# Will this change to a Trainium2 kernel pass its check?

The kernel runs 3 model parts in a row (swinl, vae, smol135) on the 8 cores of one Trainium2 chip. It is written with Tile and Bass and kept as a source tree under src/, which a build step joins into one file. The check builds it, runs it in the instruction-level simulator with the race detector on, and compares the outputs with a reference. The source before the change passes.

## The change

~~~diff
--- a/src/common/exchange.py
+++ b/src/common/exchange.py
@@ -22,17 +22,16 @@
                 cc.remote_dma(theirs[g][:], t[:, 1 - r % 2, :], remote_sem=cc.sems[g], **route(arm, r ^ 1))
         for g, t in enumerate(theirs):
             cc.wait_inc(cc.sems[g], 16, acquire=[t[:]])
-def scatter(m, xs, x, pieces, stats, every, mine):
+def scatter(m, xs, x, pieces, every, mine):
     with m.tc.collective(replica_groups=EIGHT, shared_outs=[xs[:], every[:]], sems=2, alternate_barrier_sems=True) as cc:
+        inc = cc.remote_dma_broadcast_einops(every[:], mine, remote_sem=cc.sems[1], repeat="R p f -> S p R f")
         for arm, r in arms(m):
             for peer, a, b, n, engines in pieces[r]:
                 cc.remote_dma(xs[:, b : b + n, :], x[:, a : a + n, :], remote_sem=cc.sems[0], **route(arm, peer, engines))
             if not pieces[r]:
                 cc.wait_entry_barrier(synchronizes=[xs[:]])
-        stats()
-        inc = cc.remote_dma_broadcast_einops(every[:], mine, remote_sem=cc.sems[1], repeat="R p f -> S p R f")
+        cc.wait_inc(cc.sems[1], inc, acquire=[every[:]])
         cc.wait_inc(cc.sems[0], 16, acquire=[xs[:]])
-        cc.wait_inc(cc.sems[1], inc, acquire=[every[:]])
 def collect(m, there, slot, mine):
     with m.tc.collective(replica_groups=EIGHT, shared_outs=[there[:]], sems=1, alternate_barrier_sems=True) as cc:
         for arm, r in arms(m):
--- a/src/common/pipes.py
+++ b/src/common/pipes.py
@@ -19,4 +19,7 @@
         i = m.nc.tensor.transpose(out=ps[:, 128 * n : 128 * n + 128], in_=block, identity=m.c.eye)
     i.then_inc(l.pe, 1)
     return ps[:, 0 : 128 * len(blocks)]
+def warm(m, bank, n):
+    for _ in range(n):
+        m.nc.tensor.matmul(m.bank[bank][:, 0:256], lhsT=m.c.eye, rhs=m.c.tab16[:], start=True, stop=True, skip_group_check=True)
 
--- a/src/schedule.py
+++ b/src/schedule.py
@@ -26,11 +26,11 @@
         swinl_front.run(m)
         exchange.swap(m, s.mixr, s.mix)
         swinl_back.run(m)
-        exchange.scatter(m, v.xs, s.xl, swinl_plan.pieces(), lambda: swinl_back.stats(m), v.st1, s.st1[:].rearrange("p k c s -> p (k c s)"))
+        exchange.scatter(m, v.xs, s.xl, swinl_plan.pieces(), v.st1, s.st1[:].rearrange("p k c s -> p (k c s)"))
         swinl_back.rows(m)
-        decode_prep.run(m)
         vae_blocks.first(m)
         exchange.gather(m, v.st2, v.st2l[:], "R p f -> S p R f")
+        decode_prep.run(m)
         vae_blocks.second(m)
         exchange.gather(m, v.st3, v.st3l[:], "R p f -> S p R f")
         vae_attn.normed(m)
--- a/src/swinl/back.py
+++ b/src/swinl/back.py
@@ -1,4 +1,4 @@
-from src.common import consts, stream
+from src.common import consts, pipes, stream
 from src.common.order import whole
 from src.swinl import ln2, mlp, oproj, out, plan
 from src.vae import plan as vae_plan
@@ -6,6 +6,7 @@
     s, l = m.s, m.lanes[1]
     done = {}
     with m.tc.tile_critical(name="swinl_back", done=done):
+        pipes.warm(m, 4, 24)
         consts.columns(m, l, 1, 7)
         m.nc.vector.wait_ge(l.pe, 1)
         consts.evacuate(m, l, 1, 7)
@@ -18,15 +19,12 @@
         mlp.run(m, l, pe=7, act=7, dve=15)
         m.nc.scalar.preload_act_table_set("sqrt_and_others")
         out.residual_out(m, l, pe=31, act=31, dve=23)
+        out.stats(m, l, act=32, dve=26)
         done |= stream.finished(m.rings[1], loads)
         done[l.act, 32] = whole([s.xl])
         done[l.act, 34] = whole([m.c.vec[1], m.c.eps, s.mv2, s.h2, s.rs2, s.nb2, s.h2t, s.hid, s.xr, *m.bank])
-        done[l.dve, 26] = whole([m.c.vec[1], *s.mix, s.mixo, s.st2, s.mv2, s.rs2, s.nb2, s.h2, s.h2t, s.x1, s.xl, *m.bank])
+        done[l.dve, 27] = whole([m.c.vec[1], *s.mix, s.mixo, s.st2, s.mv2, s.rs2, s.nb2, s.h2, s.h2t, s.x1, s.xl, s.st1, *m.bank])
         done[l.pe, 33] = whole([m.c.rows[1], m.c.tab16, m.c.ones, s.xo, s.bo, s.mixo, *s.mixr, s.wo, s.h2, s.h2t, *s.wup, *s.wdn, s.hid, s.x1, *m.bank])
-def stats(m):
-    s, l = m.s, m.lanes[2]
-    with m.tc.tile_critical(name="swinl_stats", done={(l.dve, 1): whole([s.xl, s.st1])}):
-        out.stats(m, l)
 def rows(m):
     s, l = m.s, m.lanes[0]
     with m.tc.tile_critical(name="swinl_rows", done={(l.pe, 2): whole([s.xl, s.xr, m.c.tab16, *m.bank[:2]]), (l.dve, 1): whole([s.yo, m.bank[0]]), (l.act, 1): whole([s.yo, m.bank[1]])}):
--- a/src/swinl/out.py
+++ b/src/swinl/out.py
@@ -11,10 +11,13 @@
         else:
             S.wait_ge(l.pe, pe + 2)
             S.activation(out=out, in_=ps, func=IDENT, bias=b).then_inc(l.act, 1)
-def stats(m, l):
+def stats(m, l, act, dve):
+    V = m.nc.vector
+    V.wait_ge(l.act, act)
+    V.wait_ge(l.dve, dve)
     for k in range(4):
         for c, (a, b) in enumerate(((0, 128), (128, 160))):
-            i = m.nc.vector.bn_stats(out=m.s.st1[:, k, c, :], in_=m.s.xl[:, a:b, k])
+            i = V.bn_stats(out=m.s.st1[:, k, c, :], in_=m.s.xl[:, a:b, k])
     i.then_inc(l.dve, 1)
 def rows(m, l):
     s, V, S, P = m.s, m.nc.vector, m.nc.scalar, m.nc.tensor
--- a/src/vae/blocks.py
+++ b/src/vae/blocks.py
@@ -62,6 +62,7 @@
         V.tensor_tensor(out=v.mv[:, :, 1], in0=v.mv[:, :, 1], in1=v.d[:], op=ALU.add).then_inc(l.dve, 1)
         norms.group_scale(m, l, 4, v.mv[:].rearrange("p k c -> p (k c)"), m.c.group, "vae_g_r1", "vae_b_r1", pe=4, act=2, dve=6)
         S.preload_act_table_set("silu_and_others")
+        pipes.warm(m, 5, 16)
         activate(m, l, v.s1, lambda k: v.xs[:, :, k], 2, act=3, dve=13)
         pipes.conv(m, l, FIRST, v.wc1, v.s1, WIDE - 2, dve=14)
         S.preload_act_table_set("sqrt_and_others")
@@ -70,9 +71,9 @@
             i = V.bn_stats(out=v.st2l[:, 6 * k : 6 * k + 6], in_=m.bank[FIRST[k]][:, 1 : 1 + N])
         i.then_inc(l.dve, 1)
         done |= stream.finished(m.rings[0], rows + loads)
-        done[l.act, 7] = whole([v.wkt, v.s1, v.sd, v.sc, v.sh, v.d, v.xs, m.c.eps, *m.bank[:5]])
-        done[l.dve, 18] = whole([v.st2l, v.wkt, v.tmp, v.st1, v.mv, v.d, v.sd, v.sc, v.sh, v.s1, m.c.vec[1], m.c.edge, *m.bank[:5]])
-        done[l.pe, 9] = whole([v.wk, v.ct, v.wc1, v.mv, v.s1, m.c.tab16, m.c.tab32, m.c.ones, *m.bank[:5]])
+        done[l.act, 7] = whole([v.wkt, v.s1, v.sd, v.sc, v.sh, v.d, v.xs, m.c.eps, *m.bank[:6]])
+        done[l.dve, 18] = whole([v.st2l, v.wkt, v.tmp, v.st1, v.mv, v.d, v.sd, v.sc, v.sh, v.s1, m.c.vec[1], m.c.edge, *m.bank[:6]])
+        done[l.pe, 9] = whole([v.wk, v.ct, v.wc1, v.mv, v.s1, m.c.tab16, m.c.tab32, m.c.ones, *m.bank[:6]])
 def second(m):
     v, l, V, S, P = m.v, m.lanes[0], m.nc.vector, m.nc.scalar, m.nc.tensor
     done = {}
@@ -90,6 +91,7 @@
                 average(m, l, v.st2, dve=0)
                 norms.group_scale(m, l, 4, v.mv[:].rearrange("p k c -> p (k c)"), m.c.group16, "vae_g_r2", "vae_b_r2", pe=0, act=0, dve=3)
         S.preload_act_table_set("silu_and_others")
+        pipes.warm(m, 4, 16)
         activate(m, l, v.s2, lambda k: m.bank[FIRST[k]][:, 0 : WIDE - 2], 1, act=1, dve=10)
         pipes.conv(m, l, SECOND, v.wc2, v.s2, N, dve=11)
         S.preload_act_table_set("sqrt_and_others")
~~~

## Review

The question here is in what order the stages and collectives stand around scatter, gather and decode_prep in src/schedule.py.

~~~text
$ cat -n src/schedule.py | sed -n '1,56p'
1	from contextlib import ExitStack
2	from concourse import mybir
3	from src.common import arena, consts, exchange, order, stream
4	from src.common.api import BF16, ds
5	from src.smol135 import attn as decode_attn
6	from src.smol135 import mlp as decode_mlp
7	from src.smol135 import prep as decode_prep
8	from src.swinl import back as swinl_back
9	from src.swinl import front as swinl_front
10	from src.swinl import plan as swinl_plan
11	from src.vae import attn as vae_attn
12	from src.vae import blocks as vae_blocks
13	class Machine:
14	    pass
15	def run(tc, ins, outs):
16	    with ExitStack() as stack:
17	        m = Machine()
18	        m.tc, m.nc, m.ins, m.outs = tc, tc.nc, ins, outs
19	        arena.draw(m, stack)
20	        m.lanes = [order.lanes(m, n) for n in "abc"]
21	        m.rings = stream.rings(m)
22	        consts.place(m)
23	        nc, s, v = m.nc, m.s, m.v
24	        m.y0, m.y1 = nc.dram_tensor("y0_all", [1280, 768], BF16), nc.dram_tensor("y1_all", [768, 512], BF16)
25	        nc.gpsimd.memset(v.xs[:], 0.0)
26	        swinl_front.run(m)
27	        exchange.swap(m, s.mixr, s.mix)
28	        swinl_back.run(m)
29	        exchange.scatter(m, v.xs, s.xl, swinl_plan.pieces(), lambda: swinl_back.stats(m), v.st1, s.st1[:].rearrange("p k c s -> p (k c s)"))
30	        swinl_back.rows(m)
31	        decode_prep.run(m)
32	        vae_blocks.first(m)
33	        exchange.gather(m, v.st2, v.st2l[:], "R p f -> S p R f")
34	        vae_blocks.second(m)
35	        exchange.gather(m, v.st3, v.st3l[:], "R p f -> S p R f")
36	        vae_attn.normed(m)
37	        exchange.gather(m, v.ht[:].rearrange("p k (r t) -> p k r t", r=8), v.h[:], "R p k t -> S p k R t")
38	        vae_attn.queries(m)
39	        vae_attn.attend(m)
40	        exchange.gather(m, m.d.every, v.tail[:], "R p f -> S p R f")
41	        vae_attn.rows(m)
42	        exchange.collect(m, m.y0, lambda r: m.y0[160 * r : 160 * r + 160, :].rearrange("(s p) d -> p s d", p=80), s.yo[:80])
43	        exchange.collect(m, m.y1, lambda r: m.y1[96 * r : 96 * r + 96, :], v.yo[:96, :])
44	        store(m, 0, m.y0, s.yo[:80], lambda t: t[0:160, :].rearrange("(s p) d -> p s d", p=80), 160)
45	        store(m, 1, m.y1, v.yo[:96, :], lambda t: t[0:96, :], 96)
46	        decode_attn.run(m)
47	        exchange.gather(m, m.d.x1all, m.d.x1[:].rearrange("p f b -> p (f b)"), "R p f -> S p R f")
48	        decode_mlp.share(m)
49	        exchange.gather(m, m.d.parts, m.d.part[:], "R p f -> S p R f")
50	        decode_mlp.total(m)
51	        nc.sync.dma_start(out=outs[2][:, :], in_=m.d.yo[:16, 0:576])
52	def store(m, n, there, mine, own, first):
53	    for arm in m.tc.SwitchCoreId([mybir.EngineType.SP], n=exchange.ARMS):
54	        if arm.logical % 8 == 0:
55	            m.nc.sync.dma_start(out=own(m.outs[n]), in_=mine)
56	            m.nc.sync.dma_start(out=m.outs[n][first:, :], in_=there[first:, :])
~~~

Open hazards are the banks given to warm, the st1 wait before broadcasting, done counts, and decode_prep moved past gather. Which banks do FIRST and SECOND hold?

~~~text
$ cat -n src/vae/blocks.py | sed -n '1,80p'
1	from src.common import norms, pipes, stream
2	from src.common.api import ALU, COPY, IDENT, SILU, XY
3	from src.common.order import whole
4	from src.smol135 import keys
5	from src.smol135 import plan as decode_plan
6	from src.vae import plan
7	from src.vae.config import HALO, N, TILES, WIDE
8	FIRST, SECOND = (0, 1, 2, 3), (5, 6, 7, 4)
9	def average(m, l, every, dve):
10	    v, V = m.v, m.nc.vector
11	    part = lambda c: every[:].rearrange("p r (k c) -> p (r k) c", c=6).rearrange("p n (h c) -> p n h c", c=3)[:, :, :, c]
12	    m2 = v.m2[:].rearrange("p (n h) -> p n h", h=2)
13	    V.tensor_tensor(out=m2, in0=part(1), in1=part(1), op=ALU.mult).then_inc(l.dve, 1)
14	    V.wait_ge(l.dve, dve + 1)
15	    V.scalar_tensor_tensor(out=part(2), in0=part(2), scalar=2.0 / N, in1=m2, op0=ALU.mult, op1=ALU.add).then_inc(l.dve, 1)
16	    V.wait_ge(l.dve, dve + 2)
17	    pairs = every[:].rearrange("p r (k h c) -> p k c r h", k=TILES, c=3)[:, :, 1:3]
18	    V.tensor_reduce(out=v.mv[:], in_=pairs, axis=XY, op=ALU.add).then_inc(l.dve, 1)
19	def activate(m, l, t, src, n, act, dve):
20	    v, V, S, w = m.v, m.nc.vector, m.nc.scalar, t.shape[2]
21	    S.wait_ge(l.dve, dve)
22	    for k in range(TILES):
23	        S.activation(out=t[:, k, :], in_=src(k), func=SILU, scale=v.sc[:, k : k + 1], bias=v.sh[:, k : k + 1]).then_inc(l.act, 1)
24	        V.wait_ge(l.act, act + k + 1)
25	        for a, side in ((0, 0), (w - n, 1)):
26	            i = V.tensor_scalar(out=t[:, k, a : a + n], in0=t[:, k, a : a + n], scalar1=m.c.edge[:, side : side + 1], scalar2=None, op0=ALU.mult)
27	        i.then_inc(l.dve, 1)
28	def fold_keys(m, l):
29	    v, V, S = m.v, m.nc.vector, m.nc.scalar
30	    for e in range(4):
31	        ps = pipes.flips(m, l, e, [v.wk[:, c, 128 * e : 128 * e + 128] for c in range(4)])
32	        if e % 2 == 0:
33	            V.wait_ge(l.pe, e + 1)
34	            V.tensor_copy(v.wkt[:, e, :], ps).then_inc(l.dve, 1)
35	        else:
36	            S.wait_ge(l.pe, e + 1)
37	            S.activation(out=v.wkt[:, e, :], in_=ps, func=COPY).then_inc(l.act, 1)
38	def first(m):
39	    v, l, V, S, P = m.v, m.lanes[1], m.nc.vector, m.nc.scalar, m.nc.tensor
40	    done = {}
41	    with m.tc.tile_critical(name="vae_first", done=done):
42	        rows = plan.biases(m)
43	        stream.send(m, m.rings[0], rows)
44	        loads = decode_plan.cache(m, "k", 0) + decode_plan.cache(m, "k", 1)
45	        m.nc.sync.wait_ge(l.dve, 4)
46	        stream.send(m, m.rings[0], loads, len(rows))
47	        fold_keys(m, l)
48	        P.wait_ge(l.dve, 2)
49	        P.wait_ge(l.act, 2)
50	        stream.landed(P, m.rings[0], 0, 1)
51	        for o in range(TILES):
52	            P.matmul(m.bank[FIRST[o]][:, 0 : WIDE - 2], lhsT=v.ct[0:2, 128 * o : 128 * o + 128], rhs=m.c.ones[0:2, 0 : WIDE - 2], start=True, stop=False)
53	        V.tensor_copy(v.tmp[:, :, 0:48].rearrange("p k (r s) -> p k r s", r=4), v.st1[:, 0:4, :].rearrange("p r (k s) -> p k r s", k=4))
54	        V.tensor_copy(v.tmp[:, :, 48:54], v.st1[:, 4, :].rearrange("p (k s) -> p k s", k=4)[:, :, 0:6]).then_inc(l.dve, 1)
55	        V.wait_ge(l.dve, 3)
56	        for k in range(TILES):
57	            i = V.bn_aggr(out=v.mv[:, k, :], in_=v.tmp[:, k, :])
58	        i.then_inc(l.dve, 1)
59	        V.wait_ge(l.dve, 4)
60	        V.tensor_tensor(out=v.d[:], in0=v.mv[:, :, 0], in1=v.mv[:, :, 0], op=ALU.mult).then_inc(l.dve, 1)
61	        V.wait_ge(l.dve, 5)
62	        V.tensor_tensor(out=v.mv[:, :, 1], in0=v.mv[:, :, 1], in1=v.d[:], op=ALU.add).then_inc(l.dve, 1)
63	        norms.group_scale(m, l, 4, v.mv[:].rearrange("p k c -> p (k c)"), m.c.group, "vae_g_r1", "vae_b_r1", pe=4, act=2, dve=6)
64	        S.preload_act_table_set("silu_and_others")
65	        activate(m, l, v.s1, lambda k: v.xs[:, :, k], 2, act=3, dve=13)
66	        pipes.conv(m, l, FIRST, v.wc1, v.s1, WIDE - 2, dve=14)
67	        S.preload_act_table_set("sqrt_and_others")
68	        for k in range(TILES):
69	            V.wait_ge(l.pe, 6 + k)
70	            i = V.bn_stats(out=v.st2l[:, 6 * k : 6 * k + 6], in_=m.bank[FIRST[k]][:, 1 : 1 + N])
71	        i.then_inc(l.dve, 1)
72	        done |= stream.finished(m.rings[0], rows + loads)
73	        done[l.act, 7] = whole([v.wkt, v.s1, v.sd, v.sc, v.sh, v.d, v.xs, m.c.eps, *m.bank[:5]])
74	        done[l.dve, 18] = whole([v.st2l, v.wkt, v.tmp, v.st1, v.mv, v.d, v.sd, v.sc, v.sh, v.s1, m.c.vec[1], m.c.edge, *m.bank[:5]])
75	        done[l.pe, 9] = whole([v.wk, v.ct, v.wc1, v.mv, v.s1, m.c.tab16, m.c.tab32, m.c.ones, *m.bank[:5]])
76	def second(m):
77	    v, l, V, S, P = m.v, m.lanes[0], m.nc.vector, m.nc.scalar, m.nc.tensor
78	    done = {}
79	    with m.tc.tile_critical(name="vae_second", done=done):
80	        loads = decode_plan.cache(m, "v", 0) + decode_plan.cache(m, "v", 1)
~~~

FIRST is banks 0 to 3 and SECOND is 5, 6, 7 and 4, so the warm calls on bank 5 in first and bank 4 in second must not meet a live sum. What do lines 81 to 110 do with banks 4 to 7, before and after the insertion point in second?

~~~text
$ cat -n src/vae/blocks.py | sed -n '80,110p'
80	        loads = decode_plan.cache(m, "v", 0) + decode_plan.cache(m, "v", 1)
81	        m.nc.sync.wait_ge(l.dve, 1)
82	        stream.send(m, m.rings[1], loads)
83	        for o in range(TILES):
84	            ps = m.bank[SECOND[o]][:, 0:N]
85	            if o == 3:
86	                P.wait_ge(l.dve, 6)
87	            P.matmul(ps, lhsT=v.b2[0:1, 128 * o : 128 * o + 128], rhs=m.c.ones[0:1, 0:N], start=True, stop=False)
88	            P.matmul(ps, lhsT=m.c.eye, rhs=v.xs[:, HALO : HALO + N, o], start=False, stop=False)
89	            if o == 2:
90	                average(m, l, v.st2, dve=0)
91	                norms.group_scale(m, l, 4, v.mv[:].rearrange("p k c -> p (k c)"), m.c.group16, "vae_g_r2", "vae_b_r2", pe=0, act=0, dve=3)
92	        S.preload_act_table_set("silu_and_others")
93	        activate(m, l, v.s2, lambda k: m.bank[FIRST[k]][:, 0 : WIDE - 2], 1, act=1, dve=10)
94	        pipes.conv(m, l, SECOND, v.wc2, v.s2, N, dve=11)
95	        S.preload_act_table_set("sqrt_and_others")
96	        for k in range(TILES):
97	            V.wait_ge(l.pe, 2 + k)
98	            V.bn_stats(out=v.st3l[:, 6 * k : 6 * k + 6], in_=m.bank[SECOND[k]][:, 0:N]).then_inc(l.dve, 1)
99	            S.wait_ge(l.dve, 15 + k)
100	            S.activation(out=v.xin[:, k, :], in_=m.bank[SECOND[k]][:, 0:N], func=IDENT).then_inc(l.act, 1)
101	        P.wait_ge(l.act, 5)
102	        for j, banks in ((0, (0, 1)), (1, (2, 3)), (2, (5, 6))):
103	            if j == 2:
104	                P.wait_ge(l.act, 7)
105	            keys.flip(m, l, j, banks, pe=5 + 2 * j, act=9 + j, dve=18 + j)
106	        done |= stream.finished(m.rings[1], loads)
107	        done[l.act, 12] = whole([v.xin, v.s2, v.sd, v.sc, v.sh, v.d, m.c.eps, m.d.kt, *m.bank])
108	        done[l.dve, 18] = whole([v.st3l])
109	        done[l.dve, 21] = whole([v.st2, v.m2, v.mv, v.d, v.sd, v.sc, v.sh, v.s2, m.d.kt, m.c.vec[1], m.c.edge, *m.bank])
110	        done[l.pe, 11] = whole([v.b2, v.xs, v.wc2, v.mv, v.s2, m.d.kn, m.c.tab16, m.c.tab32, m.c.ones, *m.bank])
~~~

At o=3 line 87 in src/vae/blocks.py opens a sum in bank 4 on the tensor engine, after the tensor wait on dve 6, and line 88 adds to it, and the change writes bank 4 between that and conv. In src/common/pipes.py, which semaphore counts and banks do conv and flips use on the tensor engine?

~~~text
$ cat -n src/common/pipes.py | sed -n '1,21p'
1	from src.common.api import BF16
2	def dense(m, l, banks, w, src, n):
3	    for o in range(4):
4	        for k in range(4):
5	            i = m.nc.tensor.matmul(m.bank[banks[o]][:, 0:n], lhsT=w[:, k, 128 * o : 128 * o + 128], rhs=src[:, k, :], start=k == 0, stop=k == 3)
6	        i.then_inc(l.pe, 1)
7	def conv(m, l, banks, w, src, n, dve):
8	    P = m.nc.tensor
9	    for k in range(4):
10	        P.wait_ge(l.dve, dve + k)
11	        for o in range(4):
12	            for j in range(3):
13	                i = P.matmul(m.bank[banks[o]][:, 0:n], lhsT=w[:, j, k, 128 * o : 128 * o + 128], rhs=src[:, k, j : j + n], start=False, stop=k == 3 and j == 2)
14	            if k == 3:
15	                i.then_inc(l.pe, 1)
16	def flips(m, l, bank, blocks):
17	    ps = m.bank[bank][:].bitcast(BF16)
18	    for n, block in enumerate(blocks):
19	        i = m.nc.tensor.transpose(out=ps[:, 128 * n : 128 * n + 128], in_=block, identity=m.c.eye)
20	    i.then_inc(l.pe, 1)
21	    return ps[:, 0 : 128 * len(blocks)]
~~~

The norm scaling sits before both warm calls in src/vae/blocks.py. Which bank and counts does group_scale use, and on which engines?

~~~text
$ cat -n src/common/norms.py | sed -n '1,31p'
1	from src.common.api import ALU, SQRT
2	from src.common.consts import column
3	def token_stats(V, l, parts, st, mv, dve):
4	    for c, part in enumerate(parts):
5	        i = V.bn_stats(out=st[:, c, :], in_=part)
6	    i.then_inc(l.dve, 1)
7	    V.wait_ge(l.dve, dve + 1)
8	    V.bn_aggr(out=mv, in_=st.rearrange("p c s -> p (c s)")).then_inc(l.dve, 1)
9	def deviation(S, l, sd, var, eps):
10	    S.activation(out=sd, in_=var, func=SQRT, bias=eps).then_inc(l.act, 1)
11	def group_scale(m, l, bank, sums, matrix, gain, bias, pe, act, dve):
12	    V, P, S, v = m.nc.vector, m.nc.tensor, m.nc.scalar, m.v
13	    P.wait_ge(l.dve, dve)
14	    P.matmul(m.bank[bank][:, 0:8], lhsT=matrix, rhs=sums, start=True, stop=True).then_inc(l.pe, 1)
15	    mean, square = (m.bank[bank][:, 0:8].rearrange("p (k c) -> p k c", c=2)[:, :, c] for c in range(2))
16	    V.wait_ge(l.pe, pe + 1)
17	    V.tensor_copy(v.sh[:], mean).then_inc(l.dve, 1)
18	    V.wait_ge(l.dve, dve + 1)
19	    V.tensor_tensor(out=v.d[:], in0=v.sh[:], in1=v.sh[:], op=ALU.mult).then_inc(l.dve, 1)
20	    V.wait_ge(l.dve, dve + 2)
21	    V.tensor_tensor(out=v.d[:], in0=square, in1=v.d[:], op=ALU.subtract).then_inc(l.dve, 1)
22	    S.wait_ge(l.dve, dve + 3)
23	    deviation(S, l, v.sd[:], v.d[:], m.c.eps[:, 1:2])
24	    V.wait_ge(l.act, act + 1)
25	    V.reciprocal(v.sc[:], v.sd[:]).then_inc(l.dve, 1)
26	    V.wait_ge(l.dve, dve + 4)
27	    V.tensor_tensor(out=v.sc[:], in0=v.sc[:], in1=column(m, gain, n=4), op=ALU.mult).then_inc(l.dve, 1)
28	    V.wait_ge(l.dve, dve + 5)
29	    V.tensor_tensor(out=v.sh[:], in0=v.sh[:], in1=v.sc[:], op=ALU.mult).then_inc(l.dve, 1)
30	    V.wait_ge(l.dve, dve + 6)
31	    V.tensor_tensor(out=v.sh[:], in0=column(m, bias, n=4), in1=v.sh[:], op=ALU.subtract).then_inc(l.dve, 1)
~~~

The change moves the statistics into the swinl_back section of src/swinl/back.py. What order of steps and which done entries does that section hold before the change?

~~~text
$ cat -n src/swinl/back.py | sed -n '1,33p'
1	from src.common import consts, stream
2	from src.common.order import whole
3	from src.swinl import ln2, mlp, oproj, out, plan
4	from src.vae import plan as vae_plan
5	def run(m):
6	    s, l = m.s, m.lanes[1]
7	    done = {}
8	    with m.tc.tile_critical(name="swinl_back", done=done):
9	        consts.columns(m, l, 1, 7)
10	        m.nc.vector.wait_ge(l.pe, 1)
11	        consts.evacuate(m, l, 1, 7)
12	        oproj.own_half(m, l)
13	        oproj.run(m, l, pe=1, dve=2)
14	        m.nc.sync.wait_ge(l.pe, 5)
15	        loads = plan.rest(m) + vae_plan.weights(m)
16	        stream.send(m, m.rings[1], loads)
17	        ln2.run(m, l, pe=1, act=0, dve=2)
18	        mlp.run(m, l, pe=7, act=7, dve=15)
19	        m.nc.scalar.preload_act_table_set("sqrt_and_others")
20	        out.residual_out(m, l, pe=31, act=31, dve=23)
21	        done |= stream.finished(m.rings[1], loads)
22	        done[l.act, 32] = whole([s.xl])
23	        done[l.act, 34] = whole([m.c.vec[1], m.c.eps, s.mv2, s.h2, s.rs2, s.nb2, s.h2t, s.hid, s.xr, *m.bank])
24	        done[l.dve, 26] = whole([m.c.vec[1], *s.mix, s.mixo, s.st2, s.mv2, s.rs2, s.nb2, s.h2, s.h2t, s.x1, s.xl, *m.bank])
25	        done[l.pe, 33] = whole([m.c.rows[1], m.c.tab16, m.c.ones, s.xo, s.bo, s.mixo, *s.mixr, s.wo, s.h2, s.h2t, *s.wup, *s.wdn, s.hid, s.x1, *m.bank])
26	def stats(m):
27	    s, l = m.s, m.lanes[2]
28	    with m.tc.tile_critical(name="swinl_stats", done={(l.dve, 1): whole([s.xl, s.st1])}):
29	        out.stats(m, l)
30	def rows(m):
31	    s, l = m.s, m.lanes[0]
32	    with m.tc.tile_critical(name="swinl_rows", done={(l.pe, 2): whole([s.xl, s.xr, m.c.tab16, *m.bank[:2]]), (l.dve, 1): whole([s.yo, m.bank[0]]), (l.act, 1): whole([s.yo, m.bank[1]])}):
33	        out.rows(m, l)
~~~

The new stats waits for act 32 and dve 26 from residual_out. How many increments does residual_out in src/swinl/out.py make on each lane, and which of them cover the writes of s.xl?

~~~text
$ cat -n src/swinl/out.py | sed -n '1,30p'
1	from src.common.api import ALU, BF16, COPY, IDENT
2	from src.common.consts import column
3	def residual_out(m, l, pe, act, dve):
4	    s, V, S = m.s, m.nc.vector, m.nc.scalar
5	    for f in range(6):
6	        ps, out = m.bank[6 + f // 3][:, 160 * (f % 3) : 160 * (f % 3) + 160], s.xl[:, :, f] if f < 4 else s.xr[:, :, f - 4]
7	        b = column(m, "swinl_b_down", f)
8	        if f < 3:
9	            V.wait_ge(l.pe, pe + 1)
10	            V.tensor_scalar(out=out, in0=ps, scalar1=b, scalar2=None, op0=ALU.add).then_inc(l.dve, 1)
11	        else:
12	            S.wait_ge(l.pe, pe + 2)
13	            S.activation(out=out, in_=ps, func=IDENT, bias=b).then_inc(l.act, 1)
14	def stats(m, l):
15	    for k in range(4):
16	        for c, (a, b) in enumerate(((0, 128), (128, 160))):
17	            i = m.nc.vector.bn_stats(out=m.s.st1[:, k, c, :], in_=m.s.xl[:, a:b, k])
18	    i.then_inc(l.dve, 1)
19	def rows(m, l):
20	    s, V, S, P = m.s, m.nc.vector, m.nc.scalar, m.nc.tensor
21	    for k in range(2):
22	        ps = m.bank[k][:, 0:384].bitcast(BF16)
23	        for f in range(6):
24	            src = s.xl[:, 80 * k : 80 * k + 80, f] if f < 4 else s.xr[:, 80 * k : 80 * k + 80, f - 4]
25	            i = P.transpose(out=ps[:80, 128 * f : 128 * f + 128], in_=src, identity=m.c.eye)
26	        i.then_inc(l.pe, 1)
27	    V.wait_ge(l.pe, 1)
28	    V.tensor_copy(s.yo[:80, 0, :], m.bank[0][:80, 0:384].bitcast(BF16)).then_inc(l.dve, 1)
29	    S.wait_ge(l.pe, 2)
30	    S.activation(out=s.yo[:80, 1, :], in_=m.bank[1][:80, 0:384].bitcast(BF16), func=COPY).then_inc(l.act, 1)
~~~

The stats waits 32 and 26 match the increments of residual_out. Whether decode_prep may move past the gather is open. Which tiles, lanes and engines does src/smol135/prep.py touch?

~~~text
$ cat -n src/smol135/prep.py | sed -n '1,16p'
1	from src.common.api import ALU
2	from src.common.consts import column
3	from src.common.order import whole
4	def run(m):
5	    d, l, V, G = m.d, m.lanes[2], m.nc.vector, m.nc.gpsimd
6	    tails = (d.w3, d.wg, d.wu)
7	    fills = [(d.sc, d.sc[:, 11, :], -1e30), (d.vnew, d.vnew[:], 0.0), (d.kr, d.kr[:], 0.0), (d.qr, d.qr[:], 0.0), (d.raw, d.raw[:], 0.0), (d.swap, d.swap[:], 0.0), (d.x, d.x[:], 0.0), (d.x1, d.x1[:], 0.0), (d.part, d.part[:], 0.0)]
8	    with m.tc.tile_critical(name="decode_prep", done={(l.pool, 1): whole([t for t, _, _ in fills]), (l.dve, 1): whole([d.rt, m.c.vec[1], m.c.sel, *tails])}):
9	        for _, view, value in fills:
10	            i = G.memset(view, value)
11	        i.then_inc(l.pool, 1)
12	        for t in tails:
13	            V.memset(t[64:128, 4, :], 0.0)
14	        for k, name in enumerate(("smol135_cos", "smol135_sin")):
15	            i = V.tensor_scalar(out=d.rt[:, k, :, :].rearrange("p s h -> p (s h)"), in0=m.c.sel[:, 4 * k : 4 * k + 4], scalar1=column(m, name), scalar2=None, op0=ALU.mult)
16	        i.then_inc(l.dve, 1)
~~~

decode_prep names no bank. The back stage reaches the banks through other modules. In src/swinl/oproj.py, which banks are written first after the new warm calls on bank 4, and under which waits?

~~~text
$ cat -n src/swinl/oproj.py | sed -n '1,19p'
1	from src.common.api import ds
2	def own_half(m, l):
3	    for g in range(3):
4	        i = m.nc.vector.tensor_copy(m.s.mixo[:, g, :], m.s.mix[g][:, ds(m.half_dve, 1), :].rearrange("p h t -> p (h t)"))
5	    i.then_inc(l.dve, 1)
6	def run(m, l, pe, dve):
7	    s, P = m.s, m.nc.tensor
8	    spots = [(k, c, m.bank[2 * k + c][:80, 0:384], slice(384 * c, 384 * c + 384)) for k in range(2) for c in range(2)]
9	    for k, c, ps, cols in spots:
10	        P.matmul(ps, lhsT=m.c.eye[:80, :80], rhs=s.xo[:80, k, cols], start=True, stop=False)
11	        P.matmul(ps, lhsT=m.c.ones[:, 0:80], rhs=s.bo[:, cols], start=False, stop=False)
12	    P.wait_ge(l.dve, dve)
13	    for g in range(3):
14	        for k, c, ps, cols in spots:
15	            P.matmul(ps, lhsT=s.mixo[:, g, 80 * k : 80 * k + 80], rhs=s.wo[:, g, cols], start=False, stop=False)
16	    for k, c, ps, cols in spots:
17	        for g in range(3):
18	            i = P.matmul(ps, lhsT=s.mixr[g][:, 80 * k : 80 * k + 80], rhs=s.wo[:, 3 + g, cols], start=False, stop=g == 2)
19	        i.then_inc(l.pe, 1)
~~~

oproj opens sums in banks 0 to 3, not 4. In vae_second the new warm passes skip_group_check and start for an open sum in bank 4. What do the docs say of a matmul with start set on PSUM columns where a sum is open?

~~~text
$ grep -rnE 'start=True|start_tensor|overwrites? .*PSUM|start flag' docs
(library or docs, not printed)
~~~

Which done entries does src/swinl/front.py give for the banks, tab16 and the lane of its section?

~~~text
$ cat -n src/swinl/front.py | sed -n '1,50p'
1	from src.common import consts, stream
2	from src.common.order import Lanes, whole
3	from src.swinl import attn, ln1, plan, qkv
4	from src.swinl.config import ACT, ACT_ORDER, DVE, DVE_ORDER, PAIRS, PE, PE_ORDER
5	def steps(m, l, at):
6	    one = {"S": attn.scores, "M": attn.maximum, "X": attn.exp, "O": attn.mix, "L": attn.log, "R": attn.reciprocal, "N": attn.divide}
7	    two = {"T": (attn.flip, 0), "U": (attn.flip, 1), "E": (attn.evacuate, 0), "F": (attn.evacuate, 1)}
8	    for name in (*PE_ORDER, *DVE_ORDER, *ACT_ORDER):
9	        kind, n = name[0], int(name[1:])
10	        if kind in one:
11	            one[kind](m, l, n, at)
12	        elif kind in two:
13	            two[kind][0](m, l, n, at, two[kind][1])
14	        else:
15	            (qkv.project if kind in "KQV" else qkv.evacuate)(m, l, name, at)
16	    for p in range(PAIRS):
17	        qkv.spread(m, l, p, at)
18	def run(m):
19	    nc, c, s, l = m.nc, m.c, m.s, m.lanes[0]
20	    done = {}
21	    with m.tc.tile_critical(name="swinl_front", done=done):
22	        first = plan.front(m)
23	        stream.send(m, m.rings[0], first[:8])
24	        m.pid_dve = nc.vector.snap(nc.vector.partition_id())
25	        m.half_dve = nc.vector.snap(m.pid_dve % 2)
26	        pid = nc.sync.snap(nc.sync.partition_id())
27	        stream.send(m, m.rings[0], first[8:], 8)
28	        second = plan.back(m, pid)
29	        late = consts.late(m)
30	        nc.sync.wait_ge(l.dve, 3)
31	        stream.send(m, m.rings[0], second, len(first), late, m.latesem)
32	        consts.load(m, l)
33	        ln1.run(m, l, pe=0, act=0, dve=3)
34	        nc.scalar.preload_act_table_set("natural_log_exp_and_others")
35	        at = Lanes(pe=7, act=6, dve=20, pool=2)
36	        stream.landed(nc.vector, m.rings[0], plan.TABLES)
37	        nc.vector.tensor_copy(c.tab16[:, 128:256], c.tab32[:, 128:256]).then_inc(l.dve, 1)
38	        at = at._replace(dve=at.dve + 1)
39	        steps(m, l, at)
40	        nc.scalar.preload_act_table_set("sqrt_and_others")
41	        pe, act, dve, pool = at.pe + len(PE), at.act + len(ACT), at.dve + len(DVE), at.pool + PAIRS
42	        done |= stream.finished(m.rings[0], first + second)
43	        for g in range(3):
44	            done[l.dve, at.dve + DVE[f"N{g}"]] = [s.mix[g][:]]
45	        done[m.vecsem, 16 * len(consts.EARLY)] = [c.rows[0][:]]
46	        done[m.latesem, 16 * len(late)] = [c.rows[1][:]]
47	        done[l.pool, pool] = whole([s.qz, s.qt, s.p])
48	        done[l.act, act] = whole([c.vec[0], c.eps, s.mv, s.rs, s.ht, s.kt, s.p, s.mx, s.pt, s.ln, s.rec, *m.bank])
49	        done[l.pe, pe] = whole([c.tab16, c.ones, s.h, s.ht, s.wq, s.wk, s.wv, *s.bias, s.qz, s.kt, s.v, s.p, s.pt, c.rows[0], *m.bank])
50	        done[l.dve, dve] = done.get((l.dve, dve), []) + whole([c.tab16, c.tab32, c.ones, c.ones32, c.eps, c.vec[0], s.bo, c.rows1, s.x, s.h, s.st, s.mv, s.rs, s.ht, s.qt, s.v, s.bv, s.mx, s.pt, s.rec, *m.bank])
~~~

The grep pointed to docs/trainium-docs/memories/02-psum.md, lines 166 to 173: in the simulator a matmul with start clears the written bits of the bank on the quadrants its output touches, and with the group check skipped, a start that clears another group's bits shows as wrong numbers and not as an error. Front ends with all banks in three done entries. What do the lines say of the group check for a matmul that passes with the skip, as the warm of bank 4 does ahead of conv, whose matmuls carry no skip?

~~~text
$ cat -n docs/trainium-docs/memories/02-psum.md | sed -n '162,176p'
(library or docs, not printed)
~~~

The group check page showed that a matmul which skips the check is left out of the group check and opens no group, and that the wrong numbers of one group's start clearing another's bits are caught by a comparison; whether the later conv raises was not settled by those lines. What does the check report for the changed kernel?

## Verdict

1. The change adds warm matmuls, moves the statistics into swinl_back, sends the st1 broadcast before the arms, and moves decode_prep.
2. Statistics: residual_out raises act to 32 at f=3 and dve from 23 to 26, so the new waits cover s.xl; done at dve 27 covers s.st1.
3. decode_prep writes its own d tiles on the vector and Pool engines, in lane 2, and names no bank. Its placement against earlier readers rests on Tile's done entries; likely safe.
4. swinl_back warms bank 4 before its own sums; front lists the banks in done. vae_first warms bank 5, outside FIRST and group_scale's bank 4. No sum is open there.
5. vae_second: SECOND is (5, 6, 7, 4). At o=3 lines 87 and 88 put bias v.b2 and residual v.xs into bank 4, columns 0 to 95, and leave the sum open. The added warm(m, 4, 16) follows on the same tensor queue with start=True over columns 0 to 255 and replaces them by eye times tab16. conv then adds with start=False, and line 98 and line 100 read the result. skip_group_check takes the warm itself out of the group check. Channels 384 to 511 lose bias and residual. A simulator complaint at conv stays possible; wrong numbers weigh most.

Forecast: wrong values.

## The check

~~~text
tile_stack_swinl_vae_smol135.py: 32 modules, 1424 lines
Relative error of output 0 in the simulator: 3.998e-03
Relative error of output 1 in the simulator: 4.249e-01
Relative error of output 2 in the simulator: 4.254e-01
E   AssertionError: relative error 4.248699e-01 > 2e-2 in output 1
E   assert 0.4248698818375372 < 0.02
1 failed
~~~

## Finding the cause

The check reported errors of 0.425 in output 1 and also 0.425 in output 2, while output 0 stays at 0.004. Does the decode input come from the vae result through tail and every, so that one cause could explain both outputs?

~~~text
$ grep -rnE 'tail|d\.every|warm\(|\.xin' src
src/swinl/back.py:9:        pipes.warm(m, 4, 24)
src/vae/attn.py:21:                V.tensor_scalar(out=v.h[:, k, :], in0=v.xin[:, k, :], scalar1=sc, scalar2=sh, op0=ALU.mult, op1=ALU.add).then_inc(l.dve, 1)
src/vae/attn.py:23:                S.activation(out=v.h[:, k, :], in_=v.xin[:, k, :], func=IDENT, scale=sc, bias=sh).then_inc(l.act, 1)
src/vae/attn.py:24:        done[l.act, 3] = whole([v.h, v.xin, v.sd, v.sc, v.sh, v.d, m.c.eps])
src/vae/attn.py:25:        done[l.dve, 12] = whole([v.h, v.xin, v.st3, v.m2, v.mv, v.d, v.sd, v.sc, v.sh, m.c.vec[1], m.bank[0]])
src/vae/attn.py:140:            V.scalar_tensor_tensor(out=v.yt[:, o, :], in0=m.bank[(0, 1, 2, 7)[o]][:, 0:N], scalar=column(m, "vae_b_o", o), in1=v.xin[:, o, :], op0=ALU.add, op1=ALU.add).then_inc(l.dve, 1)
src/vae/attn.py:142:        V.tensor_copy(v.tail[:].rearrange("p (k t) -> p k t", k=4), v.yt[:, :, 80:96]).then_inc(l.dve, 1)
src/vae/attn.py:146:        done[l.dve, 17] = whole([v.p, v.sm, v.mx, v.hn, v.pt, v.ph, v.mix, v.yt, v.tail, v.xin, m.c.vec[1], *m.bank])
src/vae/blocks.py:65:        pipes.warm(m, 5, 16)
src/vae/blocks.py:94:        pipes.warm(m, 4, 16)
src/vae/blocks.py:102:            S.activation(out=v.xin[:, k, :], in_=m.bank[SECOND[k]][:, 0:N], func=IDENT).then_inc(l.act, 1)
src/vae/blocks.py:109:        done[l.act, 12] = whole([v.xin, v.s2, v.sd, v.sc, v.sh, v.d, m.c.eps, m.d.kt, *m.bank])
src/schedule.py:40:        exchange.gather(m, m.d.every, v.tail[:], "R p f -> S p R f")
src/common/arena.py:40:    ("v_mix", B, 4, 96), ("v_yt", B, 4, 96), ("v_tail", B, 64), ("v_yo", B, 512),
src/common/pipes.py:22:def warm(m, bank, n):
src/smol135/attn.py:10:    mine = d.every[:, 7, :].rearrange("p (k t) -> p k t", k=4)[:, :, ds(m.pid_dve * 2, 2)]
src/smol135/attn.py:154:        done[l.dve, 33] = whole([d.wo, d.every, d.x, d.sq, d.t, d.r, d.h, m.c.vec[1], d.raw, d.swap, d.vnew, d.qa, d.rt, d.qr, d.kr, d.sc, m.c.newmask, d.nx, d.mx, d.m18, d.dg, d.mb, m.c.tab32, d.e, d.es, d.rec, d.rs2, m.c.sel, d.un, d.mix, d.x1, *m.bank])
src/smol135/prep.py:6:    tails = (d.w3, d.wg, d.wu)
src/smol135/prep.py:8:    with m.tc.tile_critical(name="decode_prep", done={(l.pool, 1): whole([t for t, _, _ in fills]), (l.dve, 1): whole([d.rt, m.c.vec[1], m.c.sel, *tails])}):
src/smol135/prep.py:12:        for t in tails:
~~~

The grep showed the chain: bank 4 goes through v.xin into v.yt, v.tail and d.every, which src/smol135/attn.py line 10 reads, so one cause may explain outputs 1 and 2. Does moving the warm matmuls of vae_second ahead of the sum in bank 4 bring both below the limit?

The comparison names output 1, with 4.249e-01 against 2e-2; output 2 shows 4.254e-01. In vae_second the tile group o=3 of SECOND is bank 4. On the tensor queue its bias matmul with start=True and its residual matmul from v.xs fill columns 0 to 95. The added line pipes.warm(m, 4, 16) comes next on the same queue, starts anew on bank 4, and leaves eye times tab16 in columns 0 to 255. conv then adds its products to that with start=False, so channels 384 to 511 lose v.b2 and v.xs. The bank is copied to v.xin, which feeds v.yt and, through v.tail and d.every, the decode stage, which likely explains output 2. skip_group_check takes the warm matmuls themselves out of the group check.

~~~diff
--- a/src/vae/blocks.py
+++ b/src/vae/blocks.py
@@ -85,13 +85,13 @@
             ps = m.bank[SECOND[o]][:, 0:N]
             if o == 3:
                 P.wait_ge(l.dve, 6)
+                pipes.warm(m, 4, 16)
             P.matmul(ps, lhsT=v.b2[0:1, 128 * o : 128 * o + 128], rhs=m.c.ones[0:1, 0:N], start=True, stop=False)
             P.matmul(ps, lhsT=m.c.eye, rhs=v.xs[:, HALO : HALO + N, o], start=False, stop=False)
             if o == 2:
                 average(m, l, v.st2, dve=0)
                 norms.group_scale(m, l, 4, v.mv[:].rearrange("p k c -> p (k c)"), m.c.group16, "vae_g_r2", "vae_b_r2", pe=0, act=0, dve=3)
         S.preload_act_table_set("silu_and_others")
-        pipes.warm(m, 4, 16)
         activate(m, l, v.s2, lambda k: m.bank[FIRST[k]][:, 0 : WIDE - 2], 1, act=1, dve=10)
         pipes.conv(m, l, SECOND, v.wc2, v.s2, N, dve=11)
         S.preload_act_table_set("sqrt_and_others")
~~~

The kernel likely passes. The 16 warm matmuls run after dve 6, when group_scale's sums in bank 4 have been read, and before the bias matmul with start=True reopens the bank. Outputs 1 and 2 should likely fall below 2e-2, with output 0 unchanged near 4e-03.

~~~text
tile_stack_swinl_vae_smol135.py: 32 modules, 1424 lines
Relative error of output 0 in the simulator: 3.998e-03
Relative error of output 1 in the simulator: 4.599e-03
Relative error of output 2 in the simulator: 5.428e-03
1 passed
~~~

The fix was run again with one part left out at a time (lines of the changed kernel):
- src/vae/blocks.py:88: not needed, the check passes without it.
- src/vae/blocks.py:94: needed, the last part left.

What is left of the fix, which passes:

~~~diff
--- a/src/vae/blocks.py
+++ b/src/vae/blocks.py
@@ -91,7 +91,6 @@
                 average(m, l, v.st2, dve=0)
                 norms.group_scale(m, l, 4, v.mv[:].rearrange("p k c -> p (k c)"), m.c.group16, "vae_g_r2", "vae_b_r2", pe=0, act=0, dve=3)
         S.preload_act_table_set("silu_and_others")
-        pipes.warm(m, 4, 16)
         activate(m, l, v.s2, lambda k: m.bank[FIRST[k]][:, 0 : WIDE - 2], 1, act=1, dve=10)
         pipes.conv(m, l, SECOND, v.wc2, v.s2, N, dve=11)
         S.preload_act_table_set("sqrt_and_others")
~~~

## Why

In vae_second of src/vae/blocks.py the bias matmul with start=True and the residual matmul from v.xs leave an open sum in bank 4, columns 0 to 95. The added pipes.warm(m, 4, 16) came next on the tensor queue and replaced it, with start=True over columns 0 to 255, before conv added its products with start=False. Outputs 1 and 2 were off by 0.425. With that line alone taken out of the change, the check passes; it also passed with the same warm matmuls ahead of the bias matmul, after the wait on dve 6. In these runs, warm matmuls between the seeding of bank 4 and conv failed, while versions with nothing writing bank 4 between its seed and conv's sums held.

Read before the verdict: src/schedule.py:1-56, src/vae/blocks.py:1-80, src/vae/blocks.py:80-110, src/common/pipes.py:1-21, src/common/norms.py:1-31, src/swinl/back.py:1-33, src/swinl/out.py:1-30, src/smol135/prep.py:1-16, src/swinl/oproj.py:1-19, src/swinl/front.py:1-50, docs/trainium-docs/memories/02-psum.md:162-176.
